# Will this change to a Trainium2 kernel pass its check?

The kernel runs 3 model parts in a row (fastc, vitl, phimoe) on the 8 cores of one Trainium2 chip. It is written with Tile and Bass and kept as a source tree under src/, which a build step joins into one file. The check builds it, runs it in the instruction-level simulator with the race detector on, and compares the outputs with a reference. The source before the change passes.

## The change

~~~diff
--- a/src/common/rsqrt.py
+++ b/src/common/rsqrt.py
@@ -2,20 +2,21 @@
 from src.common.context import ALU, F32, P
 I32 = mybir.dt.int32
 GUESS = 1597463007.0
-STEPS = 3
+SCALE = 256.0
 def rsqrt(ctx, out, v, eps):
     nc, (rows, n) = ctx.nc, v.shape
-    t = [ctx.small.tile([P, n], F32, name=f"rs{i}_{n}", tag=f"rs{i}_{n}")[0:rows, :] for i in range(3)]
-    x, a, y = t
-    nc.vector.tensor_scalar(x, v, float(eps), None, ALU.add)
-    nc.vector.tensor_scalar(a.bitcast(I32), x.bitcast(I32), 1, None, ALU.logical_shift_right)
-    nc.vector.tensor_scalar(y.bitcast(I32), a.bitcast(I32), -1.0, GUESS, ALU.mult, ALU.add)
-    for i in range(STEPS):
+    x, a, y = (ctx.small.tile([P, n], F32, name=f"rs{i}_{n}", tag=f"rs{i}_{n}")[0:rows, :] for i in range(3))
+    def times_square(y, x):
         if n == 1:
             nc.vector.scalar_tensor_tensor(a, y, x, y, ALU.mult, ALU.mult)
         else:
-            nc.vector.tensor_tensor(a, y, y, ALU.mult)
-            nc.vector.tensor_tensor(a, a, x, ALU.mult)
-        nc.vector.tensor_scalar(a, a, -0.5, 1.5, ALU.mult, ALU.add)
-        nc.vector.tensor_tensor(out if i == STEPS - 1 else y, y, a, ALU.mult)
+            nc.vector.tensor_tensor(a, y, x, ALU.mult)
+            nc.vector.tensor_tensor(a, a, y, ALU.mult)
+    nc.vector.tensor_scalar(x, v, float(eps), SCALE, ALU.add, ALU.mult)
+    nc.vector.tensor_scalar(a.bitcast(I32), x.bitcast(I32), 1, None, ALU.logical_shift_right)
+    nc.vector.tensor_scalar(y.bitcast(I32), a.bitcast(I32), -1.0, GUESS, ALU.mult, ALU.add)
+    times_square(y, x)
+    nc.vector.scalar_tensor_tensor(y, a, 3.0, y, ALU.subtract, ALU.mult)
+    times_square(y, x)
+    nc.vector.scalar_tensor_tensor(out, a, 12.0, y, ALU.subtract, ALU.mult)
 
--- a/src/common/softmax.py
+++ b/src/common/softmax.py
@@ -1,39 +1,77 @@
 from concourse import mybir
 from src.common.context import ACT, ALU, AXIS, BF16, F32, P
-from src.common.matmul import accumulate
 E = 64
 BLOCK = 512
+BANK = 512
+LAG = 3
+ENGINES = {mybir.EngineType.PE, mybir.EngineType.Activation, mybir.EngineType.DVE}
 def blocks(n, size=BLOCK):
     return [(at, min(size, n - at)) for at in range(0, n, size)]
-def row_max(ctx, q, k, q0, nq):
-    nc, nk = ctx.nc, k.shape[1]
-    row = ctx.ps("maxrow", [E + 1, nq])
-    for i in range(nq // P):
-        at = q0 + i * P
-        s = ctx.ps("scores", [P, nk])
-        for lo, n in blocks(nk):
-            nc.tensor.matmul(s[:, lo:lo + n], lhsT=q[0:E, at:at + P], rhs=k[0:E, lo:lo + n], start=True, stop=True)
-        m = ctx.small.tile([P, 1], F32, name="rowmax", tag="rowmax")
-        nc.vector.reduce_max(m, s, AXIS.X)
-        ctx.free(s)
-        diag = ctx.small.tile([P, P], BF16, name="diagmax", tag="diagmax")
-        nc.vector.tensor_scalar(diag, ctx.consts.identity, m, -1.0, ALU.mult, ALU.mult)
-        nc.tensor.matmul(row[:, i * P:(i + 1) * P], lhsT=ctx.consts.last_of_65, rhs=diag, start=True, stop=True)
-    nc.vector.tensor_copy(q[E:E + 1, q0:q0 + nq], row[E:E + 1, :])
-    ctx.free(row)
-def attend(ctx, q, k, v, q0, nq, scale, out):
-    nc, tiles = ctx.nc, k.shape[1] // P
-    row_max(ctx, q, k, q0, nq)
-    p = ctx.sb("p", [P, tiles, nq])
-    mix = ctx.ps("mix", [P, nq])
-    for t in range(tiles):
-        s = ctx.ps("shifted", [P, nq])
-        nc.tensor.matmul(s, lhsT=k[:, t * P:(t + 1) * P], rhs=q[:, q0:q0 + nq], start=True, stop=True)
-        nc.scalar.activation(p[:, t, :], s, ACT.Exp, scale=scale)
-        ctx.free(s)
-    accumulate(nc, mix, [(v[:, t, :], p[:, t, :]) for t in range(tiles)])
-    inverse = ctx.sb("inverse", [E, nq], F32)
-    nc.vector.reciprocal(inverse, mix[E:P, :])
-    nc.vector.tensor_tensor(out, mix[0:E, :], inverse, ALU.mult)
-    ctx.free(p, mix, inverse)
+class Block:
+    def __init__(self, q, k, v, q0, nq, out):
+        self.q, self.k, self.v, self.q0, self.nq, self.out = q, k, v, q0, nq, out
+        self.keys = k.shape[1]
+class Attention:
+    def __init__(self, ctx, scale):
+        self.ctx, self.scale, self.turn = ctx, scale, 0
+        self.first = [ctx.ps(f"scores{i}", [P, 2, BANK]) for i in range(2)]
+        self.second = [ctx.ps(f"shifted{i}", [P, BANK]) for i in range(2)]
+        self.mix, self.row = ctx.ps("mix", [P, BANK]), ctx.ps("maxrow", [E + 1, BANK])
+    def close(self):
+        self.ctx.free(*self.first, *self.second, self.mix, self.row)
+    def _bank_pair(self):
+        self.turn += 1
+        return self.first[self.turn % 2]
+    def maxima(self, b):
+        nc, ctx, tiles = self.ctx.nc, self.ctx, b.nq // P
+        wide = 2 * BANK
+        rest = b.keys - wide
+        tops = ctx.small.tile([P, 2, 4], F32, name="tops", tag="tops")
+        query = lambda i: b.q[0:E, b.q0 + i * P:b.q0 + (i + 1) * P]
+        def main(i):
+            s = self._bank_pair()
+            for h in range(2):
+                nc.tensor.matmul(s[:, h, :], lhsT=query(i), rhs=b.k[0:E, h * BANK:(h + 1) * BANK], start=True, stop=True)
+            nc.vector.reduce_max(tops[:, 0, i:i + 1], s[:, :, :].rearrange("p a b -> p (a b)"), AXIS.X)
+        def remainder():
+            s = self._bank_pair()[:, :, :].rearrange("p a (b c) -> p (a b) c", c=rest)
+            for i in range(tiles):
+                nc.tensor.matmul(s[:, i, :], lhsT=query(i), rhs=b.k[0:E, wide:b.keys], start=True, stop=True)
+            nc.vector.reduce_max(tops[:, 1, 0:tiles], s[:, 0:tiles, :], AXIS.X)
+        def rows():
+            top = tops[:, 0, :]
+            if rest:
+                top = ctx.small.tile([P, 4], F32, name="top", tag="top")
+                nc.vector.tensor_tensor(top[:, 0:tiles], tops[:, 0, 0:tiles], tops[:, 1, 0:tiles], ALU.max)
+            diag = ctx.small.tile([P, 4, P], BF16, name="diag", tag="diag", bufs=2)
+            for i in range(tiles):
+                nc.gpsimd.tensor_scalar(diag[:, i, :], ctx.consts.identity, top[:, i:i + 1], -1.0, ALU.mult, ALU.mult)
+            nc.tensor.matmul(self.row[:, 0:b.nq], lhsT=ctx.consts.last_of_65, rhs=diag[:, 0:tiles, :], start=True, stop=True)
+            nc.scalar.copy(b.q[E:E + 1, b.q0:b.q0 + b.nq], self.row[E:E + 1, 0:b.nq])
+        return [lambda i=i: main(i) for i in range(tiles)] + ([remainder] if rest else []) + [rows]
+    def run(self, todo, between=None):
+        nc, ctx = self.ctx.nc, self.ctx
+        with ctx.tc.manual_schedule(engines=ENGINES):
+            for item in self.maxima(todo[0]):
+                item()
+            for at, b in enumerate(todo):
+                tiles = b.keys // P
+                items = self.maxima(todo[at + 1]) if at + 1 < len(todo) else []
+                p = ctx.sb("p", [P, tiles, b.nq])
+                for t in range(tiles + LAG):
+                    if t < tiles:
+                        s = self.second[t % 2][:, 0:b.nq]
+                        nc.tensor.matmul(s, lhsT=b.k[:, t * P:(t + 1) * P], rhs=b.q[:, b.q0:b.q0 + b.nq], start=True, stop=True)
+                        nc.scalar.activation(p[:, t, :], s, ACT.Exp, scale=self.scale)
+                    if t >= LAG:
+                        u = t - LAG
+                        nc.tensor.matmul(self.mix[:, 0:b.nq], lhsT=b.v[:, u, :], rhs=p[:, u, :], start=u == 0, stop=u == tiles - 1)
+                    if items and t >= 1:
+                        items.pop(0)()
+                for item in items:
+                    item()
+                inverse = ctx.sb("inverse", [E, b.nq], F32)
+                nc.vector.reciprocal(inverse, self.mix[E:P, 0:b.nq])
+                nc.vector.tensor_tensor(b.out, self.mix[0:E, 0:b.nq], inverse, ALU.mult)
+                ctx.free(p, inverse)
 
--- a/src/common/stream.py
+++ b/src/common/stream.py
@@ -1,12 +1,15 @@
 from src.common.context import BF16
+SLOTS = 10
+DONE = 16
 class Load:
     def __init__(self, name, *parts, shape=None):
         self.name = name
         self.parts = parts if shape else [(slice(None), parts[0])]
         self.shape = shape or parts[0].shape
 class Stream:
-    def __init__(self, arena, queue):
-        self.arena, self.queue, self.todo, self.tiles = arena, queue, [], {}
+    def __init__(self, tc, arena, queue):
+        self.tc, self.arena, self.queue, self.todo, self.tiles, self.issued = tc, arena, queue, [], {}, 0
+        self.sems = [tc.alloc_semaphore(f"stream{i}") for i in range(SLOTS)]
     def add(self, loads):
         self.todo += loads
         self.pump()
@@ -17,8 +20,11 @@
             if tile is None:
                 return
             self.todo.pop(0)
-            for at, view in load.parts:
-                self.queue.dma_start(out=tile[at], in_=view)
+            sem = self.sems[self.issued % SLOTS]
+            self.issued += 1
+            with self.tc.tile_critical(name=load.name, done={(sem, DONE * len(load.parts)): [tile]}):
+                for at, view in load.parts:
+                    self.queue.dma_start(out=tile[at], in_=view).then_inc(sem, DONE)
             self.tiles[load.name] = tile
     def get(self, name):
         assert name in self.tiles, f"{name} is not loaded yet; next is {self.todo[0].name if self.todo else None}"
--- a/src/fastc/attention.py
+++ b/src/fastc/attention.py
@@ -1,6 +1,6 @@
 from src.common.context import ACT, ALU, BF16, F32, P
 from src.common.matmul import accumulate, transpose
-from src.common.softmax import attend, blocks
+from src.common.softmax import Attention, Block, blocks
 from src.fastc.config import A, B, D, E, EXTRA, FIRST_A, HEADS, KD, N, OWN, PAD
 from src.fastc.ffn import normed, project
 def send_qkv(ctx, vectors, h):
@@ -79,8 +79,9 @@
     mix = ctx.sb("mix_all", [E, PAD + N + PAD])
     nc.gpsimd.memset(mix[:, 0:PAD], 0.0)
     nc.gpsimd.memset(mix[:, PAD + N:], 0.0)
-    for lo, n in blocks(N):
-        attend(ctx, q, k, v, lo, n, 0.125, mix[:, PAD + lo:PAD + lo + n])
+    run = Attention(ctx, 0.125)
+    run.run([Block(q, k, v, lo, n, mix[:, PAD + lo:PAD + lo + n]) for lo, n in [(0, 256), (256, 512), (768, 512)]])
+    run.close()
     ctx.free(q, k, v)
     got = collect(ctx, mix)
     ctx.free(mix)
--- a/src/main.py
+++ b/src/main.py
@@ -15,7 +15,7 @@
         small = stack.enter_context(tc.tile_pool(name="small", bufs=4))
         ctx = Ctx(tc, ins, outs, arena, small)
         ctx.exchange = Exchange(tc)
-        ctx.stream = Stream(arena, tc.nc.sync)
+        ctx.stream = Stream(tc, arena, tc.nc.sync)
         pid = tc.nc.sync.partition_id()
         ctx.consts = Consts(ctx, pid)
         ctx.stream.add([*fastc_plan.loads(ins), *vitl_plan.loads(ins), *phimoe_plan.loads(ins)])
--- a/src/vitl/attention.py
+++ b/src/vitl/attention.py
@@ -1,7 +1,7 @@
 from src.common.context import ALU, BF16, CORES, F32, P
 from src.common.matmul import accumulate
 from src.common.norm import normalize, turned
-from src.common.softmax import attend, blocks
+from src.common.softmax import Attention, Block, blocks
 from src.vitl.config import D, E, EPS, HALF, KH, MINE, N, OWN
 def gather_rows(ctx, y):
     n = ctx.sb("n", [P, HALF])
@@ -41,9 +41,9 @@
     ctx.free(every)
     mix = ctx.sb("mix_all", [P, CORES, OWN])
     flat = mix[:, :, :].rearrange("p r f -> p (r f)")
-    for lo, n in blocks(N):
-        for i in range(2):
-            attend(ctx, q[i], k[i], v[i], lo, n, 0.125, flat[i * E:(i + 1) * E, lo:lo + n])
+    run = Attention(ctx, 0.125)
+    run.run([Block(q[i], k[i], v[i], lo, n, flat[i * E:(i + 1) * E, lo:lo + n]) for i in range(2) for lo, n in blocks(N)])
+    run.close()
     ctx.free(*q, *k, *v)
     got = ctx.sb("got", [P, CORES, OWN])
     ctx.exchange.scatter((got[:, :, :], mix[:, :, :], "R P S F -> S P R F"))
~~~

## Review

The diff rewrites src/common/stream.py so that each load runs in a tile_critical section with a semaphore out of ten, chosen by issue order. In the file before the change, which lines allocate the tiles, start the loads and hand them out, and what does the pump do when no memory is free?

~~~text
$ cat -n src/common/stream.py | sed -n '1,50p'
1	from src.common.context import BF16
2	class Load:
3	    def __init__(self, name, *parts, shape=None):
4	        self.name = name
5	        self.parts = parts if shape else [(slice(None), parts[0])]
6	        self.shape = shape or parts[0].shape
7	class Stream:
8	    def __init__(self, arena, queue):
9	        self.arena, self.queue, self.todo, self.tiles = arena, queue, [], {}
10	    def add(self, loads):
11	        self.todo += loads
12	        self.pump()
13	    def pump(self):
14	        while self.todo:
15	            load = self.todo[0]
16	            tile = self.arena.sb(load.name, load.shape, BF16, space="ring", must=False)
17	            if tile is None:
18	                return
19	            self.todo.pop(0)
20	            for at, view in load.parts:
21	                self.queue.dma_start(out=tile[at], in_=view)
22	            self.tiles[load.name] = tile
23	    def get(self, name):
24	        assert name in self.tiles, f"{name} is not loaded yet; next is {self.todo[0].name if self.todo else None}"
25	        return self.tiles[name]
26	    def done(self, *names):
27	        for n in names:
28	            self.arena.free(self.tiles.pop(n))
29	        self.pump()
~~~

Lines 13 to 29 allocate with arena.sb in space "ring", issue the transfers on one queue, and return when the tile is None; done frees and pumps again. The call to arena.sb leads to the arena, whose file is likely src/common/arena.py. How are ring slots, PSUM banks and frees placed, and what wait does reuse carry?

~~~text
$ cat -n src/common/arena.py | sed -n '1,80p'
1	from concourse import bass, mybir
2	BANK = 2048
3	BANKS = 8
4	SIZE = {mybir.dt.bfloat16: 2, mybir.dt.float32: 4}
5	class Space:
6	    def __init__(self, lo, hi):
7	        self.clock, self.free = 0, [(lo, hi, 0)]
8	    def take(self, n):
9	        best = None
10	        for i in range(len(self.free)):
11	            end, age = self.free[i][0], 0
12	            for lo, hi, freed in self.free[i:]:
13	                if lo != end:
14	                    break
15	                end, age = hi, max(age, freed)
16	                if end - self.free[i][0] >= n:
17	                    if best is None or age < best[0]:
18	                        best = (age, self.free[i][0])
19	                    break
20	        if best is None:
21	            return None
22	        start, stop, kept = best[1], best[1] + n, []
23	        for lo, hi, freed in self.free:
24	            if hi <= start or lo >= stop:
25	                kept.append((lo, hi, freed))
26	                continue
27	            if lo < start:
28	                kept.append((lo, start, freed))
29	            if hi > stop:
30	                kept.append((stop, hi, freed))
31	        self.free = sorted(kept)
32	        return start
33	    def give(self, lo, n):
34	        self.clock += 1
35	        self.free = sorted([*self.free, (lo, lo + n, self.clock)])
36	    def room(self):
37	        return sum(hi - lo for lo, hi, _ in self.free)
38	class Arena:
39	    def __init__(self, tc, stack, ring_bytes, work_bytes):
40	        self.tc, self.live, self.count = tc, {}, 0
41	        self.sbuf = stack.enter_context(tc.tile_pool(name="arena", bufs=1))
42	        self.psum = stack.enter_context(tc.tile_pool(name="banks", bufs=1, space=bass.MemoryType.PSUM))
43	        self.spaces = {"ring": Space(0, ring_bytes), "work": Space(ring_bytes, ring_bytes + work_bytes), "psum": Space(0, BANKS)}
44	    def _name(self, name):
45	        self.count += 1
46	        return f"{name}_{self.count}"
47	    def _bytes(self, shape, dtype):
48	        n = SIZE[dtype]
49	        for d in shape[1:]:
50	            n *= d
51	        return n
52	    def sb(self, name, shape, dtype=mybir.dt.bfloat16, space="work", must=True):
53	        n = -(-self._bytes(shape, dtype) // 32) * 32
54	        at = self.spaces[space].take(n)
55	        if at is None:
56	            assert not must, f"no room for {name} {shape}: {self.spaces[space].room()} bytes free in pieces {self.spaces[space].free}"
57	            return None
58	        name = self._name(name)
59	        tile = self.sbuf.tile(list(shape), dtype, name=name, tag=name, offset=at)
60	        self.live[id(tile)] = (space, at, n, tile)
61	        return tile
62	    def ps(self, name, shape, dtype=mybir.dt.float32):
63	        n = -(-self._bytes(shape, dtype) // BANK)
64	        at = self.spaces["psum"].take(n)
65	        assert at is not None, f"no bank for {name}"
66	        name = self._name(name)
67	        tile = self.psum.tile(list(shape), dtype, name=name, tag=name, offset=at * BANK)
68	        self.live[id(tile)] = ("psum", at, n, tile)
69	        return tile
70	    def free(self, *tiles):
71	        for t in tiles:
72	            space, at, n, _ = self.live.pop(id(t))
73	            self.spaces[space].give(at, n)
~~~

The arena places each tile by offset and lines 70 to 73 only return the range, with no wait in them. Attention takes 2 x 2 + 2 x 1 + 1 + 1 = 8 banks of the 8 in line 3. Hazards: waits on ring reuse in tile_critical, semaphore counts per slot, and order inside manual_schedule. Where are both sections and the done argument defined or described?

~~~text
$ grep -rnE 'manual_schedule|tile_critical|def alloc_semaphore|done=' docs
(library or docs, not printed)
~~~

The last result pointed to docs/trainium-docs/programming-models/02-tile.md, lines 118 to 194, for critical sections, the done argument and manual schedules. Under which conditions does a section with done= order memory and its shared semaphores, and what does an ordered engine region promise?

~~~text
$ cat -n docs/trainium-docs/programming-models/02-tile.md | sed -n '116,195p'
(library or docs, not printed)
~~~

For listed tiles, the page makes later users wait, makes body instructions wait for earlier users, and holds the increments of a semaphore's next section back until the previous section has reached its count; 16 x parts matches one load of 16 per part. Open: eight free banks, q and k row 64, remote writes into reused bytes. The diff's hunk in fastc/attention.py leads here: what is live around run?

~~~text
$ cat -n src/fastc/attention.py | sed -n '1,80p'
1	from src.common.context import ACT, ALU, BF16, F32, P
2	from src.common.matmul import accumulate, transpose
3	from src.common.softmax import attend, blocks
4	from src.fastc.config import A, B, D, E, EXTRA, FIRST_A, HEADS, KD, N, OWN, PAD
5	from src.fastc.ffn import normed, project
6	def send_qkv(ctx, vectors, h):
7	    nc, get, cols = ctx.nc, ctx.stream.get, vectors.cols
8	    q, k, v = get("fq"), get("fk"), get("fv")
9	    sqk, sv = ctx.sb("send_qk", [P, HEADS, OWN]), ctx.sb("send_v", [E, HEADS, OWN])
10	    for r in range(HEADS):
11	        at = slice(r * E, (r + 1) * E)
12	        ps = ctx.ps("qk", [P, OWN])
13	        accumulate(nc, ps[0:E, :], [(q[:, t, at], h[:, t, 0:OWN]) for t in range(KD)])
14	        accumulate(nc, ps[E:P, :], [(k[:, t, at], h[:, t, 0:OWN]) for t in range(KD)])
15	        nc.vector.tensor_scalar(sqk[:, r, :], ps, cols["b_qk"][:, r:r + 1], None, ALU.add)
16	        ctx.free(ps)
17	        ps = ctx.ps("v", [E, OWN])
18	        accumulate(nc, ps, [(v[:, t, at], h[:, t, 0:OWN]) for t in range(KD)])
19	        nc.scalar.activation(sv[:, r, :], ps, ACT.Identity, bias=cols["b_v"][0:E, r:r + 1])
20	        ctx.free(ps)
21	    ctx.stream.done("fq", "fk", "fv")
22	    qk, vt = ctx.sb("got_qk", [P, HEADS, OWN]), ctx.sb("got_v", [E, HEADS, OWN])
23	    ctx.exchange.scatter((qk[:, :, :], sqk[:, :, :], "R P S F -> S P R F"), (vt[:, :, :], sv[:, :, :], "R P S F -> S P R F"))
24	    ctx.free(sqk, sv)
25	    return qk, vt
26	def rope(ctx, qk, cos, sin):
27	    nc = ctx.nc
28	    flat = qk[:, :, :].rearrange("p r i -> p (r i)")
29	    cosf, sinf = (t[:, :, :].rearrange("p r i -> p (r i)") for t in (cos, sin))
30	    t1, t2 = ctx.sb("rope1", [P, N]), ctx.sb("rope2", [P, N])
31	    nc.vector.tensor_tensor(t1, flat, cosf, ALU.mult)
32	    for lo, n in blocks(N):
33	        ps = ctx.ps("swapped", [P, n])
34	        nc.tensor.matmul(ps, lhsT=ctx.consts.swap, rhs=flat[:, lo:lo + n], start=True, stop=True)
35	        nc.vector.tensor_tensor(t2[:, lo:lo + n], ps, sinf[:, lo:lo + n], ALU.mult)
36	        ctx.free(ps)
37	    q, k = ctx.sb("q", [E + 1, N]), ctx.sb("k", [E + 1, N])
38	    nc.vector.memset(k[E:E + 1, :], 1.0)
39	    v1, v2 = (t[:, :].rearrange("p (r i) -> p r i", i=OWN) for t in (t1, t2))
40	    nc.vector.tensor_tensor(q[0:E, 0:FIRST_A].rearrange("p (r i) -> p r i", i=B), v1[0:E, :, A:OWN], v2[0:E, :, A:OWN], ALU.add)
41	    nc.vector.tensor_tensor(q[0:E, FIRST_A:N].rearrange("p (r i) -> p r i", i=A), v1[0:E, :, 0:A], v2[0:E, :, 0:A], ALU.add)
42	    nc.vector.tensor_tensor(k[0:E, :], t1[E:P, :], t2[E:P, :], ALU.add)
43	    ctx.free(t1, t2, qk)
44	    return q, k
45	def values(ctx, vt):
46	    nc = ctx.nc
47	    flat = vt[:, :, :].rearrange("p r i -> p (r i)")
48	    v = ctx.sb("v", [P, N // P, 2 * E])
49	    nc.gpsimd.memset(v[:, :, E:2 * E], 1.0)
50	    for t in range(0, N // P, 5):
51	        ps = ctx.ps("v_turned", [P, 5, E], BF16)
52	        for i in range(5):
53	            transpose(ctx, ps[:, i, :], flat[:, (t + i) * P:(t + i + 1) * P])
54	        nc.vector.tensor_copy(v[:, t:t + 5, 0:E], ps)
55	        ctx.free(ps)
56	    ctx.free(vt)
57	    return v
58	def collect(ctx, mix):
59	    nc = ctx.nc
60	    sa, sb = ctx.sb("send_a", [E, HEADS, A + 2 * PAD]), ctx.sb("send_b", [E, HEADS, B + 2 * PAD])
61	    for r in range(HEADS):
62	        nc.gpsimd.tensor_copy(sa[:, r, :], mix[:, FIRST_A + r * A:FIRST_A + (r + 1) * A + 2 * PAD])
63	        nc.gpsimd.tensor_copy(sb[:, r, :], mix[:, r * B:(r + 1) * B + 2 * PAD])
64	    ga, gb = ctx.sb("got_a", [E, HEADS, A + 2 * PAD]), ctx.sb("got_b", [E, HEADS, B + 2 * PAD])
65	    ctx.exchange.scatter((ga[:, :, :], sa[:, :, :], "R P S F -> S P R F"), (gb[:, :, :], sb[:, :, :], "R P S F -> S P R F"))
66	    extra = ctx.sb("mix_b", [E, HEADS, EXTRA])
67	    pieces = [(0, gb, PAD, B + PAD), (B + PAD, ga, PAD + A, PAD), (B + 2 * PAD, gb, 0, PAD), (B + 3 * PAD, ga, 0, PAD)]
68	    for to, src, at, n in pieces:
69	        nc.vector.tensor_copy(extra[:, :, to:to + n], src[:, :, at:at + n])
70	    ctx.free(sa, sb, gb)
71	    return ga, extra
72	def attention(ctx, vectors, tables, parts):
73	    nc, cols = ctx.nc, vectors.cols
74	    h = normed(ctx, parts, cols["g_a"], cols["b_a"])
75	    qk, vt = send_qkv(ctx, vectors, h)
76	    ctx.free(h)
77	    q, k = rope(ctx, qk, *tables)
78	    v = values(ctx, vt)
79	    mix = ctx.sb("mix_all", [E, PAD + N + PAD])
80	    nc.gpsimd.memset(mix[:, 0:PAD], 0.0)
~~~

The same open points hold for the second caller, whose hunk in the diff runs blocks for both heads of src/vitl/attention.py and whose key length sets rest in maxima. Which tiles and PSUM banks are live around that call, and who writes row 64 of k?

~~~text
$ cat -n src/vitl/attention.py | sed -n '1,70p'
1	from src.common.context import ALU, BF16, CORES, F32, P
2	from src.common.matmul import accumulate
3	from src.common.norm import normalize, turned
4	from src.common.softmax import attend, blocks
5	from src.vitl.config import D, E, EPS, HALF, KH, MINE, N, OWN
6	def gather_rows(ctx, y):
7	    n = ctx.sb("n", [P, HALF])
8	    normalize(ctx, n, y, EPS)
9	    ps = turned(ctx, [(n, OWN)], KH)
10	    mine, every = ctx.sb("mine", [P, KH, OWN]), ctx.sb("every", [P, KH, CORES, OWN])
11	    ctx.nc.vector.tensor_copy(mine, ps)
12	    ctx.exchange.gather((every[:, :, :, :], mine[:, :, :], "R p c f -> S p c R f"))
13	    ctx.free(n, ps, mine)
14	    return every
15	def qkv(ctx, every, folded, bias, v_row):
16	    nc = ctx.nc
17	    rows = every[:, :, :, :].rearrange("p c r f -> p c (r f)")
18	    q, k, v = ([ctx.sb(f"{x}{i}", s) for i in range(2)] for x, s in (("q", [E + 1, N]), ("k", [E + 1, N]), ("v", [P, N // P, 2 * E])))
19	    for i in range(2):
20	        nc.gpsimd.memset(k[i][E:E + 1, :], 1.0)
21	        nc.gpsimd.memset(v[i][:, :, E:2 * E], 1.0)
22	    for lo, n in blocks(N):
23	        for which, dst in ((0, q), (1, k)):
24	            ps = ctx.ps("qk", [P, n])
25	            accumulate(nc, ps, [(folded[:, t, which, :], rows[:, t, lo:lo + n]) for t in range(KH)])
26	            for i in range(2):
27	                at = slice(i * E, (i + 1) * E)
28	                nc.vector.tensor_scalar(dst[i][0:E, lo:lo + n], ps[at, :], bias[at, which:which + 1], None, ALU.add)
29	            ctx.free(ps)
30	    for t in range(N // P):
31	        ps = ctx.ps("v", [P, MINE])
32	        accumulate(nc, ps, [*((rows[:, c, t * P:(t + 1) * P], folded[:, c, 2, :]) for c in range(KH)), (ctx.consts.ones_row[:, 0:P], v_row)])
33	        for i in range(2):
34	            nc.vector.tensor_copy(v[i][:, t, 0:E], ps[:, i * E:(i + 1) * E])
35	        ctx.free(ps)
36	    return q, k, v
37	def attention(ctx, vectors, folded, bias, v_row, y):
38	    nc = ctx.nc
39	    every = gather_rows(ctx, y)
40	    q, k, v = qkv(ctx, every, folded, bias, v_row)
41	    ctx.free(every)
42	    mix = ctx.sb("mix_all", [P, CORES, OWN])
43	    flat = mix[:, :, :].rearrange("p r f -> p (r f)")
44	    for lo, n in blocks(N):
45	        for i in range(2):
46	            attend(ctx, q[i], k[i], v[i], lo, n, 0.125, flat[i * E:(i + 1) * E, lo:lo + n])
47	    ctx.free(*q, *k, *v)
48	    got = ctx.sb("got", [P, CORES, OWN])
49	    ctx.exchange.scatter((got[:, :, :], mix[:, :, :], "R P S F -> S P R F"))
50	    ctx.free(mix)
51	    x = ctx.sb("x", [OWN, D], F32)
52	    for half in range(2):
53	        at = slice(half * HALF, (half + 1) * HALF)
54	        ps = ctx.ps("o", [OWN, HALF])
55	        w = [ctx.stream.get(f"vo{r // 4}")[:, r % 4, at] for r in range(CORES)]
56	        accumulate(nc, ps, [*((got[:, r, :], w[r]) for r in range(CORES)), (ctx.consts.ones_row[:, 0:OWN], vectors.rows["b_o"][:, at])])
57	        nc.vector.tensor_tensor(x[:, at], ps, y, ALU.add)
58	        ctx.free(ps)
59	    ctx.stream.done("vo0", "vo1")
60	    ctx.free(got)
61	    return x
~~~

In both callers the PSUM tiles taken ahead of the attention are freed before it, row 64 of k is set to 1.0, and q columns are split by block; no bank of these lines is live around run. Both call ctx.exchange.scatter after the attention. Which semaphores does that exchange use (likely src/common/exchange.py)?

~~~text
$ cat -n src/common/exchange.py | sed -n '1,70p'
1	from src.common.context import CORES
2	GROUP = [list(range(CORES))]
3	class Exchange:
4	    def __init__(self, tc):
5	        self.tc = tc
6	    def _send(self, moves, **how):
7	        tc = self.tc
8	        with tc.collective(replica_groups=GROUP, shared_outs=[d for d, _, _ in moves], sems=len(moves)) as cc:
9	            for sem, (dst, src, pattern) in zip(cc.sems, moves):
10	                inc = cc.remote_dma_broadcast_einops(dst, src, remote_sem=sem, **{how["kind"]: pattern})
11	                incs = inc if isinstance(inc, int) else 16
12	                cc.wait_inc(sem, incs, acquire=[dst])
13	    def gather(self, *moves):
14	        self._send(moves, kind="repeat")
15	    def scatter(self, *moves):
16	        self._send(moves, kind="rearrange")
~~~

What are N and OWN in the vitl config, who starts DMA transfers, who pumps the stream, and which PSUM tiles are taken elsewhere in src?

~~~text
$ grep -rnE '^N\b|^OWN|N, |alloc_semaphore|dma_start|tile_critical|nc\.sync|\.ps\(|Arena\(|Stream\(|ring|stream\.(add|done)' src
src/main.py:14:        arena = Arena(tc, stack, ring_bytes=100 * 1024, work_bytes=76 * 1024)
src/main.py:18:        ctx.stream = Stream(arena, tc.nc.sync)
src/main.py:19:        pid = tc.nc.sync.partition_id()
src/main.py:21:        ctx.stream.add([*fastc_plan.loads(ins), *vitl_plan.loads(ins), *phimoe_plan.loads(ins)])
src/vitl/config.py:2:N, OWN, MINE = 1024, 128, 128
src/vitl/layer.py:16:    ctx.exchange.gather((ends[:, :, :], y[OWN - LAST:OWN, :], "R p f -> S p R f"), (every[:, :, :], y[:, :], "R p f -> S p R f"))
src/vitl/layer.py:17:    nc.sync.dma_start(out=ctx.outs[1][:, :].rearrange("(r p) f -> p r f", p=OWN), in_=every)
src/vitl/attention.py:5:from src.vitl.config import D, E, EPS, HALF, KH, MINE, N, OWN
src/vitl/attention.py:24:            ps = ctx.ps("qk", [P, n])
src/vitl/attention.py:31:        ps = ctx.ps("v", [P, MINE])
src/vitl/attention.py:51:    x = ctx.sb("x", [OWN, D], F32)
src/vitl/attention.py:54:        ps = ctx.ps("o", [OWN, HALF])
src/vitl/attention.py:59:    ctx.stream.done("vo0", "vo1")
src/vitl/ffn.py:4:from src.vitl.config import D, DOWN_BLOCK, EPS, HALF, HID, KD, OWN, SLOPE, UP_BLOCK
src/vitl/ffn.py:7:    n = ctx.sb("n", [OWN, D])
src/vitl/ffn.py:19:        ps = ctx.ps("pre", [P, OWN])
src/vitl/ffn.py:24:            ctx.stream.done(f"vup{m // per}")
src/vitl/ffn.py:25:    y = ctx.sb("y1", [OWN, D])
src/vitl/ffn.py:26:    ps = [ctx.ps("y", [OWN, HALF]) for _ in range(2)]
src/vitl/ffn.py:33:            ctx.stream.done(f"vdown{m // per}")
src/vitl/prepare.py:19:    ps = ctx.ps("qk_bias", [P, 2])
src/vitl/prepare.py:23:    row, psr = ctx.sb("v_bias", [1, MINE]), ctx.ps("v_bias", [1, MINE])
src/vitl/prepare.py:27:    ctx.stream.done("vqkv")
src/common/norm.py:21:    ps = ctx.ps("turned", [P, chunks, total], BF16)
src/common/arena.py:39:    def __init__(self, tc, stack, ring_bytes, work_bytes):
src/common/arena.py:43:        self.spaces = {"ring": Space(0, ring_bytes), "work": Space(ring_bytes, ring_bytes + work_bytes), "psum": Space(0, BANKS)}
src/common/stream.py:16:            tile = self.arena.sb(load.name, load.shape, BF16, space="ring", must=False)
src/common/stream.py:21:                self.queue.dma_start(out=tile[at], in_=view)
src/common/consts.py:20:        nc.sync.dma_start(out=tile, in_=nc.inline_tensor(table, name="const_table")[:, :])
src/common/consts.py:29:        nc.sync.dma_start(out=self.edge, in_=edges[bass.ds(pid, 1), :].to_broadcast([P, 2]))
src/common/vectors.py:6:        queue = queue or nc.sync
src/common/vectors.py:13:                queue.dma_start(out=raw[at:at + n, span], in_=view)
src/common/vectors.py:16:        ps = ctx.ps("vector_cols", [P, P], BF16)
src/common/vectors.py:29:            queue.dma_start(out=self.line[:, at:at + n], in_=v.unsqueeze(0))
src/common/matmul.py:10:    from_psum = ctx.ps(name + "_t", [P, count], BF16)
src/common/context.py:26:        return self.arena.ps(name, shape, dtype)
src/common/softmax.py:10:    row = ctx.ps("maxrow", [E + 1, nq])
src/common/softmax.py:13:        s = ctx.ps("scores", [P, nk])
src/common/softmax.py:28:    mix = ctx.ps("mix", [P, nq])
src/common/softmax.py:30:        s = ctx.ps("shifted", [P, nq])
(83 lines in all)
~~~

The exchange uses tc.collective with its own sems and sends tiles from the callers; the stream's queue also serves the constants, vectors and an output store. Vitl has N = 1024, so rest = 0 there. The eight-bank hold now needs each earlier bank returned. Which lines outside the two attention files take PSUM or free it, and does one keep a bank?

~~~text
$ grep -rnE 'ctx\.ps\(|ctx\.free\(.*(ps|psum)|= turned\(|= \[?ctx\.ps|from_psum|free\(' src
src/vitl/layer.py:12:    ctx.free(folded, bias, v_row, y0)
src/vitl/layer.py:14:    vectors.free()
src/vitl/layer.py:18:    ctx.free(every, y)
src/vitl/attention.py:9:    ps = turned(ctx, [(n, OWN)], KH)
src/vitl/attention.py:13:    ctx.free(n, ps, mine)
src/vitl/attention.py:24:            ps = ctx.ps("qk", [P, n])
src/vitl/attention.py:29:            ctx.free(ps)
src/vitl/attention.py:31:        ps = ctx.ps("v", [P, MINE])
src/vitl/attention.py:35:        ctx.free(ps)
src/vitl/attention.py:41:    ctx.free(every)
src/vitl/attention.py:47:    ctx.free(*q, *k, *v)
src/vitl/attention.py:50:    ctx.free(mix)
src/vitl/attention.py:54:        ps = ctx.ps("o", [OWN, HALF])
src/vitl/attention.py:58:        ctx.free(ps)
src/vitl/attention.py:60:    ctx.free(got)
src/vitl/ffn.py:9:    ps = turned(ctx, [(n, OWN)], KD)
src/vitl/ffn.py:12:    ctx.free(ps, n)
src/vitl/ffn.py:19:        ps = ctx.ps("pre", [P, OWN])
src/vitl/ffn.py:22:        ctx.free(ps)
src/vitl/ffn.py:26:    ps = [ctx.ps("y", [OWN, HALF]) for _ in range(2)]
src/vitl/ffn.py:38:    ctx.free(*ps, h, hid, x, up_bias, down_bias)
src/vitl/prepare.py:19:    ps = ctx.ps("qk_bias", [P, 2])
src/vitl/prepare.py:23:    row, psr = ctx.sb("v_bias", [1, MINE]), ctx.ps("v_bias", [1, MINE])
src/vitl/prepare.py:26:    ctx.free(top, ps, psr)
src/common/norm.py:21:    ps = ctx.ps("turned", [P, chunks, total], BF16)
src/common/arena.py:70:    def free(self, *tiles):
src/common/stream.py:28:            self.arena.free(self.tiles.pop(n))
src/common/vectors.py:16:        ps = ctx.ps("vector_cols", [P, P], BF16)
src/common/vectors.py:22:        ctx.free(ps, raw)
src/common/vectors.py:32:    def free(self):
src/common/vectors.py:33:        self.ctx.free(self.all, self.raw, self.line)
src/common/matmul.py:10:    from_psum = ctx.ps(name + "_t", [P, count], BF16)
src/common/matmul.py:11:    transpose(ctx, from_psum, rows)
src/common/matmul.py:12:    return from_psum
src/common/context.py:27:    def free(self, *tiles):
src/common/context.py:28:        self.arena.free(*tiles)
src/common/softmax.py:10:    row = ctx.ps("maxrow", [E + 1, nq])
src/common/softmax.py:13:        s = ctx.ps("scores", [P, nk])
src/common/softmax.py:18:        ctx.free(s)
src/common/softmax.py:23:    ctx.free(row)
(101 lines in all)
~~~

Whether every earlier bank is back at attention also hangs on the order in which the models' parts run. The diff's hunk in src/main.py shows the setup and the stream's add of all loads. In which order do the parts run, and what is made before the layers?

~~~text
$ cat -n src/main.py | sed -n '1,60p'
1	from contextlib import ExitStack
2	from src.common.arena import Arena
3	from src.common.consts import Consts
4	from src.common.context import Ctx
5	from src.common.exchange import Exchange
6	from src.common.stream import Stream
7	from src.fastc import config as fastc_config, layer as fastc_layer, plan as fastc_plan
8	from src.phimoe import config as phimoe_config, layer as phimoe_layer, plan as phimoe_plan
9	from src.vitl import config as vitl_config, layer as vitl_layer, plan as vitl_plan
10	def input_shard_spec():
11	    return {**fastc_config.shards(), **vitl_config.shards(), **phimoe_config.shards()}
12	def tile_stack_fastc_vitl_phimoe_kernel(tc, ins, outs):
13	    with ExitStack() as stack:
14	        arena = Arena(tc, stack, ring_bytes=100 * 1024, work_bytes=76 * 1024)
15	        small = stack.enter_context(tc.tile_pool(name="small", bufs=4))
16	        ctx = Ctx(tc, ins, outs, arena, small)
17	        ctx.exchange = Exchange(tc)
18	        ctx.stream = Stream(arena, tc.nc.sync)
19	        pid = tc.nc.sync.partition_id()
20	        ctx.consts = Consts(ctx, pid)
21	        ctx.stream.add([*fastc_plan.loads(ins), *vitl_plan.loads(ins), *phimoe_plan.loads(ins)])
22	        y0 = fastc_layer.run(ctx, pid)
23	        ends = vitl_layer.run(ctx, y0)
24	        phimoe_layer.run(ctx, ends)
~~~

The row matmul of the diff has a flat [65, nq] output and a three-axis rhs of diag, and its diag goes through gpsimd. Do lines of the library's matmul compare element counts or whole shapes, and is a three-axis moving operand accepted against a two-axis output?

~~~text
$ grep -rnE 'def matmul\(|moving.*shape|rhs.*shape|free_size\(|rhs\.ndim|assert.*(rhs|moving)' lib/concourse/bass.py
(library or docs, not printed)
~~~

Main runs fastc, vitl, phimoe in turn; the last result gave no matmul shape rule, so that point stays open. The listing of 101 lines was cut at 40 and showed no line of src/fastc. Which fastc lines take or free banks, what are its N, A and B, and when does the stream pump there?

~~~text
$ grep -rnE '\.ps\(|ctx\.free\(|stream\.done|^[A-Z_, ]+ = |turned\(|columns|attention\(|normed\(' src/fastc
src/fastc/config.py:1:D, KD, HID, HEADS, E = 512, 4, 2048, 8, 64
src/fastc/config.py:2:N = 1280
src/fastc/config.py:3:A, B, PAD, TAPS = 128, 32, 4, 9
src/fastc/config.py:4:OWN = A + B
src/fastc/config.py:5:EXTRA = B + 4 * PAD
src/fastc/config.py:6:WIDE = A + EXTRA
src/fastc/config.py:7:FIRST_A = N - 8 * A
src/fastc/config.py:8:EPS = 1e-5
src/fastc/config.py:9:CONV = WIDE - 2 * PAD
src/fastc/config.py:10:CONV_B = A + 2 * PAD
src/fastc/config.py:11:COLUMNS = [("g_f1", 4), ("b_f1", 4), ("b_f1up", 16), ("g_a", 4), ("b_a", 4), ("g_c", 4), ("b_c", 4), ("g_dw", 4),
src/fastc/config.py:13:ROWS = ["b_pw1", "b_f1down", "b_o", "b_pw2", "b_f2down"]
src/fastc/layer.py:16:    parts = attention(ctx, vectors, tables, parts)
src/fastc/layer.py:25:        ctx.free(n, x)
src/fastc/layer.py:27:    ctx.free(*tables, taps, g_out, b_out)
src/fastc/layer.py:33:    ctx.free(ya, yb, ys[1])
src/fastc/conv.py:6:SLOT = 256
src/fastc/conv.py:11:        ps = ctx.ps(name, [P, KD, SLOT])
src/fastc/conv.py:17:    ctx.stream.done("pw1")
src/fastc/conv.py:30:    ctx.free(gate, value, sig)
src/fastc/conv.py:35:    stat, mean = ctx.ps("mean", [P, CONV]), ctx.sb("mean", [P, CONV], F32)
src/fastc/conv.py:41:    ctx.free(stat)
src/fastc/conv.py:43:    var, rstd = ctx.ps("var", [P, CONV]), ctx.sb("rstd", [P, CONV], F32)
src/fastc/conv.py:50:    ctx.free(var, rstd, mean, rounded, centred)
src/fastc/conv.py:54:    h = normed(ctx, parts, cols["g_c"], cols["b_c"])
src/fastc/conv.py:56:    conv = ctx.ps("conv", [P, KD, SLOT])
src/fastc/conv.py:60:    ctx.free(h, u, conv)
src/fastc/conv.py:65:    ctx.stream.done("pw2")
src/fastc/conv.py:66:    ctx.free(u2, *(x for x, _ in parts))
src/fastc/attention.py:12:        ps = ctx.ps("qk", [P, OWN])
src/fastc/attention.py:16:        ctx.free(ps)
src/fastc/attention.py:17:        ps = ctx.ps("v", [E, OWN])
src/fastc/attention.py:20:        ctx.free(ps)
src/fastc/attention.py:21:    ctx.stream.done("fq", "fk", "fv")
src/fastc/attention.py:24:    ctx.free(sqk, sv)
src/fastc/attention.py:33:        ps = ctx.ps("swapped", [P, n])
src/fastc/attention.py:36:        ctx.free(ps)
src/fastc/attention.py:43:    ctx.free(t1, t2, qk)
src/fastc/attention.py:51:        ps = ctx.ps("v_turned", [P, 5, E], BF16)
src/fastc/attention.py:55:        ctx.free(ps)
(68 lines in all)
~~~

The lines show N = 1280 and FIRST_A = 256, so the three blocks 256 + 512 + 512 cover fastc; each bank taken in fastc/attention.py before run is freed, but the cut listing left part of fastc unseen. Open: matmul shape rule, small pool's room, later placement, semaphore budget. Does the check pass with these open points?

## Verdict

1. The change pipelines attention over fixed PSUM tiles, orders PE, Activation and DVE by hand, puts stream loads into tile_critical sections and shortens rsqrt.
2. Before, Tile ordered each load and bank reuse. Now done= lists the loaded tile at 16 x parts. By 02-tile.md, body instructions still wait for earlier users of their tensors, later users of a listed tile wait for the value, and the increments on a reused semaphore wait for the previous section to reach its count. This closes the ring overwrite and the semaphore race.
3. Manual order is the written order on PE, Activation and DVE. In run, each read of p, mix, row or scores is written after its producer, and rows of the next block come before its shifted products. No backward wait was found.
4. Banks: 2 x 2 + 2 + 1 + 1 = 8 of 8 (arena.py line 3). The lines read free the banks taken before run; some fastc and helper frees were not seen.
5. Keys: fastc 1280 - 1024 = 256, and 512 / 256 x 2 = 4 slots for at most 4 tiles; vitl 1024 leaves rest 0. Fastc blocks cover 256 + 512 + 512 = 1280. Query columns differ between blocks, so row 64 overwrites nothing still needed.
6. rsqrt: the first step gives -2y, then a = 4r, and (4r - 12)(-2y) = 8(3 - r)y = 16 times the Newton result; sqrt(256) = 16 cancels it.
7. The weightiest risk is the full PSUM hold, likely harmless. Open: matmul shape rule, small pool room, work placement, semaphore budget.

Forecast: passes.

## The check

~~~text
tile_stack_fastc_vitl_phimoe.py: 30 modules, 1094 lines
Relative error of output 0 in the simulator: 4.608e-03
Relative error of output 1 in the simulator: 5.241e-03
Relative error of output 2 in the simulator: 6.123e-03
1 passed
~~~

## What the pass rests on

The check passed with three output errors below one percent. Safety of the stream's readers rests on the done value of 16 per part, so the value for loads of several parts matters. Which lines of src build loads with several parts and a shape?

~~~text
$ grep -rnE 'Load\(|shape=|DONE|done=' src
src/vitl/plan.py:9:    out = [Load("vqkv", *parts, shape=[P, KD, 3, MINE])]
src/vitl/plan.py:10:    out += [Load(f"vo{i}", tiled(w["o"][i * D // 2:(i + 1) * D // 2, :])) for i in range(2)]
src/vitl/plan.py:11:    out += [Load(f"vup{i}", tiled(w["up"][:, i * UP_BLOCK:(i + 1) * UP_BLOCK])) for i in range(HID // UP_BLOCK)]
src/vitl/plan.py:12:    return out + [Load(f"vdown{i}", tiled(w["down"][i * DOWN_BLOCK:(i + 1) * DOWN_BLOCK, :])) for i in range(HID // DOWN_BLOCK)]
src/common/stream.py:3:DONE = 16
src/common/stream.py:5:    def __init__(self, name, *parts, shape=None):
src/common/stream.py:25:            with self.tc.tile_critical(name=load.name, done={(sem, DONE * len(load.parts)): [tile]}):
src/common/stream.py:27:                    self.queue.dma_start(out=tile[at], in_=view).then_inc(sem, DONE)
src/phimoe/plan.py:9:    return [Load("pk", cache["k_past"]), Load("pq", tiled(w["w_q"])), Load("pkv", *kv, shape=[P, 16, 2, P]),
src/phimoe/plan.py:10:            Load("pv", cache["v_past"]), Load("po", tiled(w["w_o"]))]
src/fastc/plan.py:8:    loads = [Load(f"{which}up{i}", tiled(up, i * 512, (i + 1) * 512)) for i in range(4)]
src/fastc/plan.py:9:    return loads + [Load(f"{which}down{i}", down[i * 1024:(i + 1) * 1024, :].rearrange("(t p) n -> p t n", p=P)) for i in range(2)]
src/fastc/plan.py:13:    out += [Load("fq", tiled(w["q"])), Load("fk", tiled(w["k"])), Load("fv", tiled(w["v"]))]
src/fastc/plan.py:14:    out += [Load("fo", w["o"][:, :].rearrange("(h e) n -> e h n", e=E)), Load("pw1", tiled(w["pw1"])), Load("pw2", tiled(w["pw2"]))]
~~~

Which files of docs hold the text of the race detector's names, SemaphoreRace and RaceCondition, and with what explanation for a wait that two transfers can satisfy?

~~~text
$ grep -rnE 'SemaphoreRace|RaceCondition' docs
(library or docs, not printed)
~~~

Loads with several parts exist: vqkv in src/vitl/plan.py line 9 and pkv in src/phimoe/plan.py line 9. The docs result explained nothing of a wait two transfers can satisfy. Does the library describe when a semaphore race is raised for such a wait?

~~~text
$ grep -rnE 'SemaphoreRace|[Ss]emaphore race|race_detect' lib/concourse
(library or docs, not printed)
~~~

The listing showed SemaphoreRace as a subclass of RaceCondition but gave no rule for when it is raised. The value 16 x parts is the sole guard listed for a tile in the stream's section. Does the check fail when tiles of several parts count as finished at 16, with the full count still listed under another key?

The done value of 16 per part guards each reader of a loaded tile: it may start once all parts have arrived. With the tile listed at 16, while the full count stays listed with no tiles, single-part loads are unchanged. For vqkv (plan.py line 9 of vitl) and pkv (phimoe), a first reader can pass after 16 of the increments that several transfers make, so their later parts are no longer ordered with it. The race detector should report a semaphore race, since increments of different transfers can meet the same wait.

~~~diff
--- a/src/common/stream.py
+++ b/src/common/stream.py
@@ -22,7 +22,7 @@
             self.todo.pop(0)
             sem = self.sems[self.issued % SLOTS]
             self.issued += 1
-            with self.tc.tile_critical(name=load.name, done={(sem, DONE * len(load.parts)): [tile]}):
+            with self.tc.tile_critical(name=load.name, done={(sem, DONE * len(load.parts)): [], (sem, DONE): [tile]}):
                 for at, view in load.parts:
                     self.queue.dma_start(out=tile[at], in_=view).then_inc(sem, DONE)
             self.tiles[load.name] = tile
~~~

The kernel should build, and the simulator run likely stops with SemaphoreRace (possibly the plain RaceCondition) on a wait for a stream semaphore ahead of a reader of vqkv or pkv, before outputs are compared.

~~~text
tile_stack_fastc_vitl_phimoe.py: 30 modules, 1094 lines
E   concourse.bass_interp.WorkerRaceCondition: Worker process crashed during simulation: 1 (exit code 1), 2 (exit code 1), 3 (exit code 1), 4 (exit code 1), 5 (exit code 1), 6 (exit code 1), 7 (exit code 1), 8 (exit code 1)
E   Worker 1 raised bass_rust.SemaphoreRace: PE (I-3903) waits for semaphore $109 stream8 >= 32, which can be met by SP (I-459) (incremented it to 32) and also by SP (I-461) (incremented it to 64): on hardware the wait may pass after either.
E   (The other workers' errors are in this exception's `raised`, and on stderr.)
1 failed
~~~

## Why

In src/common/stream.py the passing kernel lists each loaded tile in done= at DONE * len(load.parts), and each part adds DONE = 16, so the tile counts as finished once every part has arrived. The broken version listed the tile at 16; for loads of several parts the full count kept no tile. Worker 1 then raised SemaphoreRace: a PE wait for stream8 >= 32 could be met by SP's increment to 32 or by its increment to 64. The message names no tile; vqkv is likely. The runs do not isolate the eight PSUM banks, the manual order in src/common/softmax.py or the new rsqrt, which passed together. In these runs, the kernel held when readers of a tile filled by several transfers were ordered after all of them, and failed when the tile counted as finished at fewer.

Read before the verdict: src/common/stream.py:1-50, src/common/arena.py:1-80, docs/trainium-docs/programming-models/02-tile.md:116-195, src/fastc/attention.py:1-80, src/vitl/attention.py:1-70, src/common/exchange.py:1-70, src/main.py:1-60.
